# Will this change to a Trainium2 kernel pass its check?

The kernel runs 4 model parts in a row (eva02, gmlpl, whispd, pythia410) on the 8 cores of one Trainium2 chip. It is written with Tile and Bass and kept as a source tree under src/, which a build step joins into one file. The check builds it, runs it in the instruction-level simulator with the race detector on, and compares the outputs with a reference. The source before the change passes.

## The change

~~~diff
--- a/src/eva02/own.py
+++ b/src/eva02/own.py
@@ -33,24 +33,31 @@
     t = s.pool(env.nc.gpsimd.tensor_tensor(out=w.xo[:], in0=w.x1[:], in1=high(w.x1), op=Alu.subtract))
     s.keep(t, w.x1, w.xo)
 def seed_ffn(env, s, p, k, w, pair, whole):
-    eye = k.ident[:w.own, :w.own]
-    seeds = [(k.ones[:, :w.own], p.brow[1])] + [(eye, high(w.x1)), (eye, w.xo)] * whole
-    t = seed_rows(env, s, env.arena.pair(pair, 512, w.own), seeds)
+    eye = k.ident[:32, :32]
+    seeds = [(k.ones[:, :32], p.brow[1])] + [(eye, high(w.x1)), (eye, w.xo)] * whole
+    t = seed_rows(env, s, env.arena.pair(pair, 512, 32), seeds)
     s.keep(t, p.brow[1], k.ones, env.arena.pairs[pair])
     if whole:
         s.keep(t, w.x1, w.xo, k.ident)
 def sum_ffn(env, s, k, w, pair):
-    ps = env.arena.pair(pair, 512, w.own)
-    ticks = add_rows(env, s, k, ps, w.land, w.n, 16)
+    ps = env.arena.pair(pair, 512, 32)
+    ticks = add_rows(env, s, k, ps, w.land, 2, 16)
     s.keep(ticks[-1], w.land, k.picks[16][0])
     return ps, ticks
-def add_residual(env, s, w, ps, ticks, pair):
+def add_residual(env, s, w, pair, ticks, rows=slice(0, 32)):
     for h in range(2):
         cols = slice(h * 512, (h + 1) * 512)
         wait(env.nc.vector, ticks[h])
-        t = s.dve(env.nc.vector.tensor_tensor(out=w.out[:, cols], in0=ps[:, h, :], in1=w.x1[:, cols], op=Alu.add))
+        t = s.dve(env.nc.vector.tensor_tensor(out=w.out[rows, cols], in0=env.arena.pair(pair)[rows, h, :], in1=w.x1[rows, cols], op=Alu.add))
     s.keep(t, w.out, w.x1, env.arena.pairs[pair])
     return t
+def rest(env, s, p, k, w, pair):
+    rows = slice(32, 48)
+    ps = env.arena.pair(pair)[rows]
+    seed_rows(env, s, ps, [(k.ones[:, :16], p.brow[1])])
+    ticks = add_rows(env, s, k, ps, w.land[:, 2:3, :], 1, 16)
+    s.keep(ticks[-1], w.land, k.picks[16][0], p.brow[1], k.ones)
+    add_residual(env, s, w, pair, ticks, rows)
 def copy_out(env, s, w, ps, ready, pair):
     for h in range(2):
         wait(env.nc.scalar, ready[h])
--- a/src/eva02/pieces.py
+++ b/src/eva02/pieces.py
@@ -7,9 +7,12 @@
     def down(self, fill):
         for j in range(c.FFK):
             fill.add(lambda s, bank, j=j: self.turn_hidden(s, bank, j))
-        for i in range(self.w.n):
+        for i in range(self.w.n - 1):
             for h in range(2):
                 fill.add(lambda s, bank, i=i, h=h: self.down_half(s, bank, i, h), needs=i + h == 0)
+    def rest(self, fill):
+        for h in range(2):
+            fill.add(lambda s, bank, h=h: self.down_half(s, bank, self.w.n - 1, h))
     def turn_hidden(self, s, bank, j):
         nc, p, w = self.nc, self.p, self.w
         ps = self.env.arena.bank16(bank, w.n * 128, c.FFW)
--- a/src/eva02/steps.py
+++ b/src/eva02/steps.py
@@ -146,8 +146,11 @@
         else:
             own.seed_ffn(env, s, p, k, w, pair, False)
             ps, ticks = own.sum_ffn(env, s, k, w, pair)
-            done = own.add_residual(env, s, w, ps, ticks, pair)
+            done = own.add_residual(env, s, w, pair, ticks)
             norm.stats(s, w.out[:].rearrange("p (h n) -> p h n", h=2), [done, None], w.out)
+def finish_rest(env, k, p, pair):
+    with Section(env, "eva_out_rest") as s:
+        own.rest(env, s, p, k, p.w["b"], pair)
 def store(env, w):
     for i in w.slots:
         t = c.ORDER[i]
--- a/src/gmlpl/steps.py
+++ b/src/gmlpl/steps.py
@@ -43,7 +43,8 @@
         done = between(s)
         warm(env, s, k, 3)
         wait(env.nc.tensor, done)
-        env.fill.put(s, 4, (7, 3, 2))
+        env.fill.put(s, 3, (7, 3, 2))
+        warm(env, s, k, 1)
         normed = spatial.norm_gate(env, s, p, w, mv)
         mixed = spatial.mix(env, s, p, k, w, (4, 5, 6), normed, ps_done)
         s.keep(mixed, pairs[2], pairs[3], w.u)
--- a/src/schedule.py
+++ b/src/schedule.py
@@ -44,7 +44,6 @@
     eva.project(env, k, e, pipe)
     Source(env, w, k, env.fill)
     eload.third(env, e, stream)
-    wload.ffn_weights(env, w, stream)
     with meet(env, "a", ea.land[:]) as m:
         eva.attend(env, pipe, 4, turn_over=True)
         m.scatter(ea.part[:], a=16)
@@ -73,6 +72,7 @@
         m.scatter(ea.part[:], a=16)
     eva.gate_and_seeds(env, k, e, 1)
     gload.wout(env, g, stream, after=eb.ht)
+    wload.ffn_weights(env, w, stream)
     with meet(env, "a", ga.rows[:], env.y0[0:2]) as m:
         eva.finish(env, k, e, "a", 1, OwnNorm(env, ga))
         m.gather(ga.xn[:], SPREAD, a=16)
@@ -93,8 +93,9 @@
     wload.output_weights(env, w, stream, "o", after=ga.st_all)
     gmlp.project_main(env, k, g, "a")
     eva.collect_hidden(env, k, e, "b")
-    EvaPieces(env, e, k, eb).down(env.fill)
-    with meet(env, "a", w.land[:, 0, :], ga.land[:], w.xb[:], env.y1[0:2], eb.land[:], w.mg[:]) as m:
+    down = EvaPieces(env, e, k, eb)
+    down.down(env.fill)
+    with meet(env, "a", w.land[:, 0, :], ga.land[:], w.xb[:], env.y1[0:2], eb.land[:, 0:2, :], w.mg[:]) as m:
         gmlp.mix(env, k, g, lambda s: normalize(env, s, eb, None))
         m.scatter(g.part3[:], whisp.TO_OWNERS, a=wc.OWN)
         gmlp.partials(env, k, g)
@@ -106,7 +107,7 @@
         m.gather(ga.out[:], TO_DRAM, a=16)
         pload.keys(env, q, stream, pcache.CHUNKS[:3], after=w.xb)
         whisp.self_norm(env, k, w)
-        m.scatter(eb.part[:], a=16)
+        m.scatter(eb.part[:, 0:2, :], a=16)
         whisp.self_attend(env, k, w)
         m.gather(w.mix[:], STATS)
     enter = Enter(env, g, k, gb)
@@ -131,9 +132,11 @@
     eva.columns(env, k, q.cols)
     pythia.turn_keys(env, k, q, pcache.CHUNKS[:3])
     pcache.clear(env, q)
-    with meet(env, "a", w.land[:, 0, :], w.y[:]) as m:
+    down.rest(env.fill)
+    with meet(env, "a", w.land[:, 0, :], eb.land[:, 2:3, :], w.y[:]) as m:
         whisp.feed_forward(env, k, w)
         m.scatter(w.pd[:], whisp.TO_OWNERS, a=wc.OWN)
+        m.scatter(eb.part[:, 2:3, :], a=16)
         whisp.seed_finish(env, k, w)
         gmlp.norm_gate(env, k, g, "b")
         pythia.turn_keys(env, k, q, pcache.CHUNKS[3:], (4, 5), (0, 1, 2))
@@ -141,6 +144,7 @@
         m.gather(w.y2own[:], whisp.TO_ALL)
     pload.values(env, q, stream, 0, after=w.y)
     pload.values(env, q, stream, 1)
+    eva.finish_rest(env, k, e, 1)
     pcache.tables(env, q)
     GmlpPieces(env, g, k, gb).output(env.fill)
     eva.pieces(env, 3)
--- a/src/whispd/enter.py
+++ b/src/whispd/enter.py
@@ -10,7 +10,6 @@
     nc = env.nc
     ps = env.arena.pair(pair, 384, c.OWN)
     seed_rows(env, s, ps, [(k.ones[:, :c.OWN], bias), (k.ident[:c.OWN, :c.OWN], p.x0)])
-    env.fill.put(s, 1)
     ticks = add_rows(env, s, k, ps, p.land, 1, c.OWN)
     s.keep(ticks[-1], p.land, p.x0, bias, k.picks[c.OWN][0], k.ident, k.ones)
     wait(nc.vector, ticks[0])
--- a/src/whispd/steps.py
+++ b/src/whispd/steps.py
@@ -75,7 +75,7 @@
         s.keep(s.now("pe"), p.xn)
         prime(env, s, k, Act.Gelu_apprx_tanh)
         hid = ffn.up(env, s, p, (0, 1, 2), ready)
-        warm(env, s, k, 1)
+        env.fill.put(s, 2, (7, 6))
         ffn.down_partial(env, s, p, 2, hid, ready)
         s.keep(hid, env.arena.pairs[0], env.arena.pairs[1])
 def seed_finish(env, k, p):
~~~

## Review

The diff splits the second-half eva feed-forward over two meetings and adds down.rest and eva.finish_rest in src/schedule.py. Which statements stand between the first meeting, down.rest and finish_rest, and which loads or clears run between them?

~~~text
$ cat -n src/schedule.py | sed -n '84,163p'
84	        gmlp.ahead(env, k, g)
85	        eva.finish_last(env, last)
86	        m.gather(eb.st_rows[:], STATS)
87	    with meet(env, "a", ga.st_all[:]) as m:
88	        gmlp.project_in(env, k, g, "a", main=False)
89	        m.gather(ga.st_rows[:], STATS)
90	    wenter.residual_rows(env, w)
91	    eva.store(env, ea)
92	    pload.down(env, q, stream, 0)
93	    wload.output_weights(env, w, stream, "o", after=ga.st_all)
94	    gmlp.project_main(env, k, g, "a")
95	    eva.collect_hidden(env, k, e, "b")
96	    EvaPieces(env, e, k, eb).down(env.fill)
97	    with meet(env, "a", w.land[:, 0, :], ga.land[:], w.xb[:], env.y1[0:2], eb.land[:], w.mg[:]) as m:
98	        gmlp.mix(env, k, g, lambda s: normalize(env, s, eb, None))
99	        m.scatter(g.part3[:], whisp.TO_OWNERS, a=wc.OWN)
100	        gmlp.partials(env, k, g)
101	        m.scatter(ga.part[:], a=16)
102	        whisp.enter_rows(env, k, w, g.bout, 1)
103	        m.gather(w.y1[:], whisp.TO_ALL)
104	        eva.pieces(env, 2, (7, 5))
105	        gmlp.finish(env, k, g, "a", ea.out, 1)
106	        m.gather(ga.out[:], TO_DRAM, a=16)
107	        pload.keys(env, q, stream, pcache.CHUNKS[:3], after=w.xb)
108	        whisp.self_norm(env, k, w)
109	        m.scatter(eb.part[:], a=16)
110	        whisp.self_attend(env, k, w)
111	        m.gather(w.mix[:], STATS)
112	    enter = Enter(env, g, k, gb)
113	    with meet(env, "a", gb.rows[:], w.pays[:]) as m:
114	        norm = OwnNorm(env, gb)
115	        eva.finish(env, k, e, "b", 2, norm)
116	        whisp.cross_enter(env, k, w, lambda s: norm.apply(s, eb.out, None))
117	        m.gather(gb.xn[:], SPREAD, a=16)
118	        whisp.cross_attend(env, k, w)
119	        m.scatter(w.pay[:], "R (S a) n -> S a R n", a=wc.OWN)
120	    wload.output_weights(env, w, stream, "co", after=w.mixt)
121	    pload.keys(env, q, stream, pcache.CHUNKS[3:])
122	    with meet(env, "a", w.xn[:], gb.st_all[:]) as m:
123	        whisp.join(env, k, w, enter)
124	        pload.attention_weights(env, q, stream, after=w.fm)
125	        pload.down(env, q, stream, 1)
126	        m.gather(w.xn2[:], whisp.TO_ALL)
127	        m.gather(gb.st_rows[:], STATS)
128	    pload.up(env, q, stream, after=w.xn)
129	    pload.bias_rows(env, q, stream)
130	    gmlp.store(env, ga)
131	    eva.columns(env, k, q.cols)
132	    pythia.turn_keys(env, k, q, pcache.CHUNKS[:3])
133	    pcache.clear(env, q)
134	    with meet(env, "a", w.land[:, 0, :], w.y[:]) as m:
135	        whisp.feed_forward(env, k, w)
136	        m.scatter(w.pd[:], whisp.TO_OWNERS, a=wc.OWN)
137	        whisp.seed_finish(env, k, w)
138	        gmlp.norm_gate(env, k, g, "b")
139	        pythia.turn_keys(env, k, q, pcache.CHUNKS[3:], (4, 5), (0, 1, 2))
140	        whisp.finish(env, k, w)
141	        m.gather(w.y2own[:], whisp.TO_ALL)
142	    pload.values(env, q, stream, 0, after=w.y)
143	    pload.values(env, q, stream, 1)
144	    pcache.tables(env, q)
145	    GmlpPieces(env, g, k, gb).output(env.fill)
146	    eva.pieces(env, 3)
147	    with meet(env, "a", gb.land[:], env.y0[2:5], q.land[:, 0, :], env.y1[2:4], q.y[:]) as m:
148	        pythia.tokens(env, k, q, w.y)
149	        eva.pieces(env, len(env.fill.left))
150	        m.scatter(gb.part[:], a=16)
151	        m.gather(eb.out[:], TO_DRAM, a=16)
152	        pythia.attend(env, k, q)
153	        m.scatter(q.part[:], whisp.TO_OWNERS, a=pc.OWN)
154	        whisp.store(env, w)
155	        eva.store(env, eb)
156	        gmlp.finish(env, k, g, "b", eb.out, 2)
157	        m.gather(gb.out[:], TO_DRAM, a=16)
158	        pythia.finish(env, k, q)
159	        m.gather(q.yown[:], whisp.TO_ALL)
160	    gmlp.store(env, gb)
161	    pythia.store(env, q)
162	def run(tc, ins, outs):
163	    env = Env(tc, ins, outs, ZONES)
~~~

Lines 112 to 119 show eva.finish for b between the first meeting and the one at line 134, ahead of which the diff puts down.rest, with OwnNorm on gb, while gb.xn gathers before finish_rest. In src/eva02/steps.py, named by the diff, what does finish read of w.out, and over which rows?

~~~text
$ cat -n src/eva02/steps.py | sed -n '95,174p'
95	def gate(env, k, p, wave, slots, pair_of):
96	    with Section(env, f"eva_gate_{wave}") as s:
97	        gate_slots(env, s, k, p, p.w[wave], slots, pair_of)
98	def gate_and_seeds(env, k, p, pair):
99	    with Section(env, "eva_gate_b") as s:
100	        env.fill.put(s, 1)
101	        gate_slots(env, s, k, p, p.w["b"], [0], extra=lambda: own.seed_ffn(env, s, p, k, p.w["a"], pair, True))
102	def gate_last(env, last):
103	    with Section(env, "eva_gate_last") as s:
104	        last.start(s)
105	        env.rank_on(env.nc.vector)
106	        env.fill.put(s, len(env.fill.left))
107	def finish_last(env, last):
108	    with Section(env, "eva_gate_out") as s:
109	        last.finish(s)
110	def gate_and_sums(env, k, p, pair):
111	    w = p.w["b"]
112	    with Section(env, "eva_gate_a") as s:
113	        gate_slots(env, s, k, p, p.w["a"], range(2), beside=lambda: own.seed_attention(env, s, p, k, w, pair))
114	        s.keep(own.sum_attention(env, s, k, w, pair), env.arena.pairs[pair])
115	def down(env, k, p, wave, slots=None, idle=0):
116	    w, pairs = p.w[wave], env.arena.pairs
117	    slots = range(w.n) if slots is None else slots
118	    with Section(env, f"eva_down_{wave}") as s:
119	        warm(env, s, k, idle)
120	        ready = None
121	        if 0 in slots:
122	            ps_done, mv = shared_stats.collect(env, s, k, w.st_all, w.mv, w.n, 6, c.EPS)
123	            s.keep(ps_done, pairs[3])
124	            env.fill.put(s, 2)
125	            ready = ffn.norm_hidden(env, s, p, k, w, mv, (4, 5, 6), ps_done)
126	            s.keep(s.now("act"), p.cols2.cols)
127	        used = {}
128	        for i in slots:
129	            used[i] = ffn.down_slot(env, s, p, w, i, i % 2, ready, used.get(i - 2))
130	def collect_hidden(env, k, p, wave):
131	    w = p.w[wave]
132	    with Section(env, f"eva_norm_{wave}") as s:
133	        done, mv = shared_stats.collect(env, s, k, w.st_all, w.mv, w.n, 6, c.EPS)
134	        s.keep(done, env.arena.pairs[3])
135	        s.keep(mv, w.mv)
136	        warm(env, s, k, 4)
137	def finish(env, k, p, wave, pair, norm, idle=0):
138	    w = p.w[wave]
139	    with Section(env, f"eva_out_{wave}") as s:
140	        warm(env, s, k, idle)
141	        if wave == "a":
142	            env.fill.put(s, 1)
143	            ps, ticks = own.sum_ffn(env, s, k, w, pair)
144	            done = own.copy_out(env, s, w, ps, norm.stats(s, ps, ticks, env.arena.pairs[pair]), pair)
145	            norm.apply(s, w.out, done)
146	        else:
147	            own.seed_ffn(env, s, p, k, w, pair, False)
148	            ps, ticks = own.sum_ffn(env, s, k, w, pair)
149	            done = own.add_residual(env, s, w, ps, ticks, pair)
150	            norm.stats(s, w.out[:].rearrange("p (h n) -> p h n", h=2), [done, None], w.out)
151	def store(env, w):
152	    for i in w.slots:
153	        t = c.ORDER[i]
154	        env.nc.sync.dma_start(out=env.outs[0][t * 128:(t + 1) * 128, :], in_=env.y0[i])
~~~

Line 150 hands the whole w.out[:] to norm.stats after add_residual; whether rows beyond those written by then are read depends on norm.stats and on how many rows eb.out holds. Where are out, land, part, own, n and the waves placed in src/eva02, and how large is each?

~~~text
$ grep -rnE '\bout\b|land|part\b|\.own\b|ORDER|lhs|hidden|waves?\b|SLOTS|scratch|Zone|zone|live|free|tile\(' src/eva02/plan.py
9:        self.x = [t(f"e_x{i}", [128, c.D]) for i in range(c.SLOTS)]
10:        self.xn = [t(f"e_xn{i}", [128, c.D]) for i in range(c.SLOTS)]
13:        self.cs = t("e_cs", [128, 2, c.SLOTS, 32])
14:        self.csx = t("e_csx", [128, 2, c.SLOTS, 128])
18:        self.ln1 = [NormBuffers(a["front"], f"e_ln1_{i}", 128, c.D, k.power) for i in range(c.SLOTS)]
29:        env.main_free = a["main"].at
37:        self.v = t("e_v", [128, c.SLOTS, c.COLS])
46:    def __init__(self, env, zone, k, w):
47:        t, n, own = zone.take, len(c.WAVES[w]), c.own_rows(w)
48:        self.name, self.slots, self.own, self.n = w, c.WAVES[w], own, n
49:        self.land = t(f"e_land_{w}", [128, n, c.D])
52:        self.part = t(f"e_part_{w}", [128, n, c.D])
59:        self.ln = NormBuffers(zone, f"e_ln2_{w}", own, c.D, k.power)
66:        self.out = env.arena["link"].take(f"e_out_{w}", [own, c.D])
~~~

The grep showed land, part and out at lines 49, 52 and 66 of src/eva02/plan.py, with out of own rows from c.own_rows and taken from the link zone. In which zones and at which offsets do land, part, hid and x1 of wave b lie, and where does main_free begin?

~~~text
$ cat -n src/eva02/plan.py | sed -n '1,75p'
1	from src.common.arena import F32
2	from src.common.columns import Columns
3	from src.common.norm import NormBuffers, STATS
4	from src.eva02 import config as c
5	class Plan:
6	    def __init__(self, env, k):
7	        a, s = env.arena, env.src
8	        t = a["front"].take
9	        self.x = [t(f"e_x{i}", [128, c.D]) for i in range(c.SLOTS)]
10	        self.xn = [t(f"e_xn{i}", [128, c.D]) for i in range(c.SLOTS)]
11	        self.ht = t("e_ht", [128, c.KT, c.TOKENS])
12	        self.wk, self.wq, self.wv = (t(f"e_w{n}", [128, c.KT, c.COLS]) for n in "kqv")
13	        self.cs = t("e_cs", [128, 2, c.SLOTS, 32])
14	        self.csx = t("e_csx", [128, 2, c.SLOTS, 128])
15	        self.ga16 = t("e_ga16", [128, 2, c.KT])
16	        self.ga = t("e_ga", [128, 2, c.KT], F32)
17	        self.raw = t("e_rawk", [128, c.TOKENS])
18	        self.ln1 = [NormBuffers(a["front"], f"e_ln1_{i}", 128, c.D, k.power) for i in range(c.SLOTS)]
19	        self.turnsin = [t("e_turnsin0", [128, c.TOKENS])]
20	        a["front"].rewind()
21	        self.wgu = t("e_wgu", [128, c.KT, 2, c.FF])
22	        self.wdown = t("e_wdown", [c.FFW, c.FFK, c.D])
23	        t = a["main"].take
24	        self.brow = [None, t("e_brow1", [1, c.D])]
25	        self.bgu = t("e_bgu", [1, 2, c.FF])
26	        self.silu = [t(f"e_silu{i}", [128, c.FF]) for i in range(2)]
27	        vec = [(n, s("eva02_" + n), 128) for n in ("g_m", "b_m")] + [(n, s("eva02_" + n), c.FFW) for n in ("g_hid", "b_hid")]
28	        self.cols2 = Columns(env, a["main"], "e2", 6, vec)
29	        env.main_free = a["main"].at
30	        self.brow[0] = t("e_brow0", [1, c.D])
31	        self.cos = t("e_cos", [128, c.TOKENS])
32	        self.sin = t("e_sin", [128, c.TOKENS])
33	        self.rot = t("e_rot", [128, 128])
34	        self.turnsin.append(t("e_turnsin1", [128, 384]))
35	        self.bq8 = t("e_bq8", [128, 1], F32)
36	        self.kk = t("e_kk", [128, c.TOKENS])
37	        self.v = t("e_v", [128, c.SLOTS, c.COLS])
38	        self.neg = [t(f"e_neg{i}", [128, 1], F32) for i in range(2)]
39	        self.sum = [t(f"e_sum{i}", [128, 1], F32) for i in range(2)]
40	        self.p = [t(f"e_p{i}", [128, c.TOKENS]) for i in range(2)]
41	        self.pt = [t(f"e_pt{i}", [128, c.TOKENS]) for i in range(2)]
42	        self.wo = t("e_wo", [128, c.D])
43	        self.w = {w: Wave(env, a["wave_" + w], k, w) for w in c.WAVES}
44	        self.cols = Columns(env, a["main"], "e", 6, [(n, s("eva02_" + n), 128) for n in ("b_q", "b_k", "b_v")])
45	class Wave:
46	    def __init__(self, env, zone, k, w):
47	        t, n, own = zone.take, len(c.WAVES[w]), c.own_rows(w)
48	        self.name, self.slots, self.own, self.n = w, c.WAVES[w], own, n
49	        self.land = t(f"e_land_{w}", [128, n, c.D])
50	        self.rows = t(f"e_rows_{w}", [128, n, c.D])
51	        self.ht = t(f"e_ht2_{w}", [128, c.KT, n * 128])
52	        self.part = t(f"e_part_{w}", [128, n, c.D])
53	        self.raw = t(f"e_raw_{w}", [128, n * 128])
54	        self.q = t(f"e_q_{w}", [128, n * 128])
55	        self.mixt = t(f"e_mixt_{w}", [128, n * 128])
56	        self.xo = t(f"e_xo_{w}", [own, c.D])
57	        self.x1 = t(f"e_x1_{w}", [own, c.D], F32)
58	        self.xn = t(f"e_xn2_{w}", [own, c.D])
59	        self.ln = NormBuffers(zone, f"e_ln2_{w}", own, c.D, k.power)
60	        self.hid = t(f"e_hid_{w}", [128, n, c.FF])
61	        self.hst = t(f"e_hst_{w}", [128, n, STATS], F32)
62	        self.st_rows = t(f"e_str_{w}", [n * STATS, 128], F32)
63	        self.st_all = t(f"e_sta_{w}", [n * STATS, 8, 128], F32)
64	        self.mv = t(f"e_mv_{w}", [128, n, 2], F32)
65	        self.hidt = t(f"e_hidt_{w}", [c.FFW, c.FFK, n * 128])
66	        self.out = env.arena["link"].take(f"e_out_{w}", [own, c.D])
~~~

Lines 47 to 66 put land, part, hidt, x1 of wave b into its zone and out into link; line 22 puts wdown into front, and line 24 puts brow1 below main_free. Which plans share these zones, from which point, and where are OwnNorm, the wave_b zone and own_rows defined?

~~~text
$ grep -rnE 'wave_b|main_free|rewind|ZONES|a\["front"\]|arena\["|\.at\b|class OwnNorm|def own_rows|^WAVES|^ORDER|^FFK|^FFW|^SLOTS|class NormBuffers' src
src/gmlpl/config.py:10:WAVES = {"a": (0, 1), "b": (2, 3)}
src/gmlpl/output.py:22:def own_rows(env, s, p, k, w, x, pair):
src/gmlpl/plan.py:9:        t = a["front"].take
src/gmlpl/plan.py:10:        env.gmlp_weights = a["front"].at
src/gmlpl/plan.py:13:        at = a["front"].at
src/gmlpl/plan.py:15:        env.gmlp_positions = at, a["front"].at
src/gmlpl/plan.py:29:            a["wave_" + w].rewind()
src/gmlpl/enter.py:3:class OwnNorm:
src/schedule.py:32:ZONES = (("const", 1792), ("front", 43520), ("main", 22528), ("wave_a", 33920), ("wave_b", 44288), ("side", 58496), ("link", 8192))
src/schedule.py:33:ORDERED = {mybir.EngineType.PE, mybir.EngineType.Activation, mybir.EngineType.DVE, mybir.EngineType.Pool}
src/schedule.py:163:    env = Env(tc, ins, outs, ZONES)
src/schedule.py:168:        k = Constants(env, env.arena["const"])
src/schedule.py:171:        env.block_diagonal = env.arena["wave_a"].end - 9216
src/common/norm.py:10:class NormBuffers:
src/common/arena.py:9:        self.nc, self.name, self.start, self.end, self.at, self.high = nc, name, start, end, start, start
src/common/arena.py:15:        assert self.at + size <= self.end, f"zone {self.name}: {name} needs {size} bytes, {self.end - self.at} left"
src/common/arena.py:16:        tensor = self.nc.alloc_sbuf_tensor_at(name, list(shape), dtype, offset=self.at)
src/common/arena.py:17:        self.at += size
src/common/arena.py:18:        self.high = max(self.high, self.at)
src/common/arena.py:20:    def rewind(self, to=None):
src/common/arena.py:21:        self.at = self.start if to is None else to
src/whispd/plan.py:11:        env.whisp_kept = a["side"].at
src/whispd/plan.py:15:        at = a["side"].at
src/whispd/plan.py:18:        env.whisp_source = at, a["side"].at
src/whispd/plan.py:23:        at = a["side"].at
src/whispd/plan.py:26:        a["side"].rewind(at)
src/whispd/plan.py:29:        at = env.whisp_outputs = a["side"].at
src/whispd/plan.py:32:        end = a["side"].at
src/whispd/plan.py:33:        a["side"].rewind(at)
src/whispd/plan.py:36:        assert a["side"].at == end
src/whispd/plan.py:45:        zone = env.arena["main"]
src/whispd/plan.py:46:        zone.rewind(env.main_free)
src/whispd/plan.py:48:        at = zone.at
src/whispd/plan.py:50:        zone.rewind(at)
src/whispd/plan.py:52:        zone.rewind(at)
src/whispd/plan.py:56:        at = zone.at
src/whispd/plan.py:58:        env.whisp_y = at, zone.at
src/whispd/plan.py:59:        zone.rewind(at)
src/whispd/plan.py:76:        zone = env.arena["wave_a"]
src/whispd/plan.py:78:        zone.rewind(start)
(73 lines in all)
~~~

Line 29 of src/gmlpl/plan.py rewinds wave_b, where e_land_b, e_part_b, e_x1_b and e_hidt_b now live longer, and own_rows of eva was not among the lines printed. Which gmlp tiles lie on wave_b, and at which sizes?

~~~text
$ cat -n src/gmlpl/plan.py | sed -n '1,70p'
1	from concourse import bass
2	from src.common.arena import F32
3	from src.common.columns import Columns
4	from src.common.norm import NormBuffers, STATS
5	from src.gmlpl import config as c
6	class Plan:
7	    def __init__(self, env, k):
8	        a, s = env.arena, env.src
9	        t = a["front"].take
10	        env.gmlp_weights = a["front"].at
11	        self.win = t("g_win", [128, c.KT, 2, c.CH])
12	        self.wout = t("g_wout", [128, c.CK, c.D])
13	        at = a["front"].at
14	        self.wpos = t("g_wpos", [128, c.TILES, c.TOKENS])
15	        env.gmlp_positions = at, a["front"].at
16	        self.wt = t("g_wt", [128, c.TILES, c.TOKENS])
17	        self.gs = t("g_gs", [128, c.CH])
18	        self.bs = t("g_bs", [128, c.CH])
19	        self.v = [t(f"g_v{i}", [128, c.CH]) for i in range(c.TILES)]
20	        t = a["link"].take
21	        self.bv = t("g_bv", [1, c.CH])
22	        self.bpos = t("g_bpos", [1, c.TOKENS])
23	        self.bout = t("g_bout", [1, c.D])
24	        me = env.rank_on(env.nc.sync)
25	        vec = [(n, s("gmlpl_" + n + "0"), 128) for n in ("g_a", "b_a")]
26	        vec += [("b_u", env.ins["gmlpl_b_in0"][bass.ds(me * c.CH, c.CH)], 128)]
27	        self.cols = Columns(env, a["link"], "g", 6, vec)
28	        for w in c.WAVES:
29	            a["wave_" + w].rewind()
30	        self.w = {w: Wave(env, a["wave_" + w], k, w) for w in c.WAVES}
31	        self.part3 = a["wave_a"].take("g_part3", [96, c.D])
32	class Wave:
33	    def __init__(self, env, zone, k, w):
34	        t, n = zone.take, len(c.WAVES[w])
35	        self.name, self.tiles, self.n = w, c.WAVES[w], n
36	        self.tokens = slice(self.tiles[0] * 128, self.tiles[-1] * 128 + 128)
37	        self.part = t(f"g_part_{w}", [128, n, c.D])
38	        self.xn = t(f"g_xn_{w}", [c.OWN, c.D])
39	        self.out = t(f"g_out_{w}", [c.OWN, c.D])
40	        self.ln = NormBuffers(zone, f"g_ln_{w}", c.OWN, c.D, k.power)
41	        self.rows = t(f"g_rows_{w}", [128, n, c.D])
42	        self.ht = t(f"g_ht_{w}", [128, c.KT, n * 128])
43	        self.land = t(f"g_land_{w}", [128, n, c.D])
44	        self.u = t(f"g_u_{w}", [128, c.CK, n * 128])
45	        self.vst = t(f"g_vst_{w}", [128, n, STATS], F32)
46	        self.st_rows = t(f"g_str_{w}", [n * STATS, 128], F32)
47	        self.st_all = t(f"g_sta_{w}", [n * STATS, 8, 128], F32)
48	        self.mv = t(f"g_mv_{w}", [128, n, 2], F32)
~~~

The read showed g_part_b, g_xn_b, g_out_b, rows, ht, land and u stacked from the start of wave_b, so g_xn_b and g_u_b may lie on e_land_b and e_part_b, and e_hidt_b lies last. Which constants size them, and which other tiles or loads stand on wave_b or on e_wdown, as pload.down in src/schedule.py may?

~~~text
$ grep -rnE 'wave_b|wdown|def down\(|^(FF|FFW|FFK|CK|CH|KT|OWN|D|STATS)(,| =)|take\(.*down|f"\{name\}|def own_rows|rewind\(.*(end|wave|front)|^WAVES' src
src/gmlpl/config.py:2:D = 768
src/gmlpl/config.py:3:KT = D // 128
src/gmlpl/config.py:4:CH = 384
src/gmlpl/config.py:5:CK = CH // 128
src/gmlpl/config.py:10:WAVES = {"a": (0, 1), "b": (2, 3)}
src/gmlpl/config.py:11:OWN = 32
src/gmlpl/output.py:22:def own_rows(env, s, p, k, w, x, pair):
src/schedule.py:32:ZONES = (("const", 1792), ("front", 43520), ("main", 22528), ("wave_a", 33920), ("wave_b", 44288), ("side", 58496), ("link", 8192))
src/common/norm.py:4:STATS = 6
src/common/norm.py:15:        self.st = zone.take(f"{name}_st", [rows, parts, STATS], F32)
src/common/norm.py:16:        self.mv = zone.take(f"{name}_mv", [rows, 2], F32)
src/common/exchange.py:5:STATS = "R p f -> S p R f"
src/whispd/config.py:3:D = 768
src/whispd/config.py:4:KT = D // 128
src/whispd/config.py:7:OWN = 12
src/whispd/config.py:14:FF = 384
src/whispd/plan.py:14:        self.wdown = t("w_wdown", [128, c.FK, c.D])
src/whispd/enter.py:9:def own_rows(env, s, p, k, bias, pair):
src/whispd/block.py:46:        t = s.dve(nc.vector.tensor_scalar(out=dst[g][:, :src.shape[-1]], in0=src, scalar1=p.cols(f"{name}{g}"), scalar2=scale, op0=Alu.add, op1=Alu.mult))
src/whispd/ffn.py:26:            mm = nc.tensor.matmul(ps[:, h, :], lhsT=p.hid[:, m, :], rhs=p.wdown[:, m, h * 384:(h + 1) * 384], start=m == 0, stop=m == c.FK - 1)
src/whispd/ffn.py:32:    s.keep(ticks[-1], p.hid, p.wdown)
src/whispd/load.py:18:    stream.load([(p.wup, p.wup[:], by_k(env, "up"))], [(p.wdown, p.wdown[:], by_k(env, "down"))], after=after)
src/pythia410/config.py:2:D = 1024
src/pythia410/config.py:3:KT = D // 128
src/pythia410/config.py:5:OWN = 6
src/pythia410/config.py:10:FF = 512
src/pythia410/output.py:22:def down(env, s, p, pair, h, ready, free=None):
src/pythia410/output.py:27:        nc.tensor.matmul(ps[:, h, :], lhsT=p.hid[:, m, :], rhs=p.wdown[h][:, m, :], start=m == 0, stop=False)
src/pythia410/output.py:37:    s.keep(ticks[1], p.hid, *p.wdown, p.mixt, p.wo)
src/pythia410/plan.py:17:        self.wdown = [None, a["front"].take("p_wdown1", [128, c.FK, c.D // 2])]
src/pythia410/plan.py:20:        self.wdown[0] = a["front"].take("p_wdown0", [128, c.FK, c.D // 2])
src/pythia410/load.py:17:def down(env, p, stream, h, after=None):
src/pythia410/load.py:18:    stream.load([(p.wdown[h], p.wdown[h][:], by_k(env, "down")[:, :, h * 512:(h + 1) * 512])], after=after)
src/eva02/config.py:4:D = 1024
src/eva02/config.py:5:KT = D // 128
src/eva02/config.py:9:FF = 336
src/eva02/config.py:10:FFK, FFW = 3, 112
src/eva02/config.py:12:WAVES = {"a": (0, 1), "b": (2, 3, 4)}
src/eva02/config.py:21:def own_rows(wave):
src/eva02/plan.py:22:        self.wdown = t("e_wdown", [c.FFW, c.FFK, c.D])
(48 lines in all)
~~~

The grep gave the sizing constants, and showed p_wdown1 at line 17 of src/pythia410/plan.py on the front zone that holds e_wdown, loaded by down at src/pythia410/load.py line 17. At which offset does p_wdown1 start, and does it reach e_wdown, which the moved down_half reads as src/eva02/plan.py line 22 suggests?

~~~text
$ cat -n src/pythia410/plan.py | sed -n '1,72p'
1	from src.common.arena import F32
2	from src.common.columns import Columns
3	from src.common.norm import NormBuffers
4	from src.pythia410 import config as c
5	class Plan:
6	    def __init__(self, env, k):
7	        a, s = env.arena, env.src
8	        zone = a["wave_a"]
9	        zone.rewind()
10	        self.kt = zone.take("p_kt", [128, c.B, c.KEYS])
11	        self.kc = [zone.take(f"p_kc{i}", [128, c.CHUNK, c.COLS]) for i in range(c.B // c.CHUNK)]
12	        assert zone.at <= env.block_diagonal
13	        zone.rewind(env.block_diagonal)
14	        self.qd = zone.take("p_qd", [128, c.B, 2 * c.B])
15	        a["front"].rewind()
16	        self.vc = [a["front"].take(f"p_vc{i}", [128, n, c.COLS]) for i, n in enumerate(c.SPLIT)]
17	        self.wdown = [None, a["front"].take("p_wdown1", [128, c.FK, c.D // 2])]
18	        assert a["front"].at <= env.gmlp_weights
19	        a["front"].rewind(env.gmlp_positions[0])
20	        self.wdown[0] = a["front"].take("p_wdown0", [128, c.FK, c.D // 2])
21	        assert a["front"].at <= env.gmlp_positions[1]
22	        zone = a["side"]
23	        zone.rewind()
24	        t = zone.take
25	        self.wqkv = t("p_wqkv", [128, c.KT, 3, c.COLS])
26	        self.wo = t("p_wo", [128, c.D])
27	        self.bqkv = t("p_bqkv", [1, 3, c.COLS])
28	        self.cs = t("p_cs", [c.B, 2, c.ROT])
29	        self.tab = t("p_tab", [c.B, 2, 4, c.ROT])
30	        self.ha = t("p_ha", [128, c.KT, c.B])
31	        self.hm = t("p_hm", [128, c.KT, c.B])
32	        vec = [(n, s("pythia410_" + n), 128) for n in ("g_a", "b_a", "g_m", "b_m", "b_up")]
33	        self.cols = Columns(env, zone, "p", 6, vec)
34	        assert zone.at <= env.whisp_kept
35	        zone.rewind(env.whisp_source[0])
36	        self.brow = [t(f"p_brow{i}", [1, c.D]) for i in range(2)]
37	        assert zone.at <= env.whisp_source[1]
38	        zone.rewind(env.whisp_outputs)
39	        self.wup = t("p_wup", [128, c.KT, c.FF])
40	        self.hid = t("p_hid", [128, c.FK, c.B])
41	        zone = a["main"]
42	        zone.rewind(env.main_free)
43	        t = zone.take
44	        self.part = t("p_part", [c.B, c.D])
45	        self.land = t("p_land", [c.B, 1, c.D])
46	        assert zone.at <= env.whisp_y[0]
47	        zone.rewind(env.whisp_y[1])
48	        self.x = t("p_x", [c.B, c.D])
49	        self.xn = t("p_xn", [c.B, c.D])
50	        self.ln = NormBuffers(zone, "p_ln", c.B, c.D, k.power)
51	        self.rt = t("p_rt", [c.B, 4, 4, c.ROT], F32)
52	        self.qkv = t("p_qkv", [c.B, 3, c.COLS])
53	        self.vt = t("p_vt", [128, c.B])
54	        self.neg = t("p_neg", [2 * c.B, 1], F32)
55	        self.sum = t("p_sum", [2 * c.B, 1], F32)
56	        self.p = t("p_p", [2 * c.B, c.KEYS])
57	        self.pt = t("p_pt", [128, 2 * c.B])
58	        self.pn = t("p_pn", [1, 2 * c.B])
59	        self.new = t("p_new", [128, c.B], F32)
60	        self.mixt = t("p_mixt", [128, c.B])
61	        self.yown = t("p_yown", [c.OWN, c.D])
62	        self.y = t("p_y", [c.B, c.D])
~~~

Lines 15 to 18 stack p_vc and then p_wdown1 from the start of front, below gmlp_weights, which would meet e_wdown after e_wgu, but the start needs c.SPLIT and c.COLS, which those lines do not show. Which values have SPLIT, COLS, B and FK in src/pythia410/config.py?

~~~text
$ grep -rnE = src/pythia410/config.py
1:ALL8 = ("core_a", "core_b", "hbm")
2:D = 1024
3:KT = D // 128
4:B = 48
5:OWN = 6
6:HD = 64
7:COLS = 128
8:PAST = 128
9:KEYS = PAST + 1
10:FF = 512
11:FK = FF // 128
12:ROT = 8
13:EPS = 1e-5
14:CHUNK = 8
15:SPLIT = (40, 8)
16:SHARDS = {
~~~

The schedule lines already printed build pload.down for half 1 at line 125, ahead of the new down.rest before line 134, and src/pythia410/load.py line 18 hands it to stream.load. How do stream.load and keep order a load against readers, and is a later reader of the same bytes refused or unguarded?

~~~text
$ grep -rnE 'def load\(|def keep\(|class Stream|def guard|def release|def take\(|def put\(|def claim|overlap|self\.busy|class Fill|BF16 =|dtype=' src
src/common/warm.py:17:class Fill:
src/common/warm.py:24:    def put(self, s, n=1, banks=(BANK,), hold=False):
src/common/section.py:55:    def keep(self, ticks, *tensors):
src/common/arena.py:10:    def take(self, name, shape, dtype=BF16):
src/common/stream.py:2:class Stream:
src/common/stream.py:8:    def load(self, *groups, queue="sp", after=None):
src/build.py:158:def load(name):
src/eva02/attention.py:21:    def take(self):
~~~

SPLIT of 40 and 8 with COLS 128 and two bytes puts p_wdown1 at 12288 to 16384 of front, inside e_wdown at 10752 to 16896, and the last grep placed load at line 8 of src/common/stream.py and keep at line 55 of src/common/section.py. On what does load wait before it writes?

~~~text
$ cat -n src/common/stream.py | sed -n '1,45p'
1	RING = 12
2	class Stream:
3	    def __init__(self, env, ring=RING):
4	        self.env = env
5	        self.sems = [env.tc.alloc_semaphore(f"load_{i}") for i in range(ring)]
6	        self.next = 0
7	        self.queues = {"sp": env.nc.sync, "act": env.nc.scalar}
8	    def load(self, *groups, queue="sp", after=None):
9	        issue = self.queues[queue]
10	        done = {}
11	        with self.env.tc.tile_critical(name="load", done=done):
12	            if after is not None:
13	                issue.keepalive_nop([issue.lower_ap(after[:])])
14	            for group in groups:
15	                sem = self.sems[self.next % len(self.sems)]
16	                self.next += 1
17	                count = 0
18	                for _, out, src in group:
19	                    issue.dma_start(out=out, in_=src).then_inc(sem, 16)
20	                    count += 16
21	                done[(sem, count)] = list({id(t): t[:] for t, _, _ in group}.values())
22	                if after is not None:
23	                    done[(sem, count)].append(after[:])
24	                    after = None
~~~

Line 13 of src/common/stream.py waits on after, and lines 11 and 21 leave the rest to tile_critical, so those lines alone do not show how p_wdown1 is ordered against e_wdown. Does the library report reads of unwritten or other tensors' memory, and does it track overlap by bytes?

~~~text
$ grep -rnE '[Uu]ninit|stale|other tensor|another tensor|different tensor|no longer|[Oo]verlap.*(tensor|alias|byte|memloc|sbuf)|alias.*(overlap|bytes)|poison|(raise|error).*([Dd]ata race|[Uu]nwritten)' lib/concourse
(library or docs, not printed)
~~~

The last grep showed check_uninitialized_reads on by default at line 176 of lib/concourse/timeline_sim.py, and did not show whether Tile tracks overlap by bytes. Will the check report a bad read? Stats rows 32 to 47 at line 150 and the race between load and late reader stay open.

## Verdict

1. The change moves the two down_half pieces of wave b's third slot from before line 97 to down.rest, before the meeting at line 134 of src/schedule.py, so it reads e_wdown later, likely in whisp.feed_forward.
2. Front starts with e_wgu, 8*2*336*2 = 10752 bytes, then e_wdown, 3*1024*2 = 6144, so 10752 to 16896. src/pythia410/plan.py lines 15 to 17 rewind front: p_vc takes (40+8)*128*2 = 12288, and p_wdown1 takes 4*512*2 = 4096, so 12288 to 16384, inside e_wdown.
3. Line 125 loads p_wdown1. Before, e_wdown's down pieces were queued at line 96 and scattered at line 109, ahead of the load. Now the last two pieces come after line 125. An ordering wait would only make them read p_wdown1's bytes, and no line read restores e_wdown. This weighs most: a read of another tensor's memory.
4. Line 150 of src/eva02/steps.py still takes stats of w.out[:] after add_residual wrote rows 0 to 31. Whether OwnNorm narrows that to 32 rows was not read; open, and it would be a bad read too.
5. On wave_b, e_land_b's third part (4096 to 6144) meets g_xn_b (3072 to 4608) and g_out_b (4608 to 6144). g_xn_b is gathered at line 117, g_out_b likely written at line 156; their waits were not read, so open.
6. Pieces in the fill, bank order, and a race if Tile does not track overlap by bytes: open, weighed below step 3.

Forecast: bad read.

## The check

~~~text
tile_stack_eva02_gmlpl_whispd_pythia410.py: 50 modules, 2734 lines
E   concourse.bass_interp.WorkerFailure: Worker process crashed during simulation: 3 (exit code 1), 4 (exit code 1), 5 (exit code 1), 6 (exit code 1), 7 (exit code 1), 8 (exit code 1)
E   Worker 3 raised RuntimeError: Attempt to read data for sbuf tensor timed_kernel/e_wdown_147 (id: 49) accessed memory that's potentially conflicting with
E     - timed_kernel/p_wdown1_327 (debug: Some(OpDebugInfo(OpDebugInfoData { op_name: None, tensorizer_id: None, filename: Some("tile_stack_eva02_gmlpl_whispd_pythia410.py"), lineno: Some(103), bass_funcname: Some("common_arena__Zone.take"), kernel_name: Some("test_tile_stack_eva02_gmlpl_whispd_pythia410:timed_kernel"), 
E    [len(self.mem_ids) = 259]
E   caused by RuntimeError: in instruction I-2917: OpDebugInfo(OpDebugInfoData { op_name: None, tensorizer_id: None, filename: Some("tile_stack_eva02_gmlpl_whispd_pythia410.py"), lineno: Some(699), bass_funcname: Some("eva02_pieces__Pieces.down_half"), kernel_name: Some("test_tile_stack_eva02_gmlpl_whispd_pythia410:timed_kernel"), 
E   (The other workers' errors are in this exception's `raised`, and on stderr.)
1 failed
~~~

## Finding the cause

The message names e_wdown read in down_half against p_wdown1, so the first hazard fired on bytes last written through p_wdown1. Where is every use of wdown and of the load that fills it, and where do the fill's puts and adds stand, so that a later place for the load can be chosen?

~~~text
$ grep -rnE 'wdown|pload\.|fill\.(put|add|left)|\.rest\(|finish_rest' src
src/gmlpl/steps.py:46:        env.fill.put(s, 3, (7, 3, 2))
src/gmlpl/pieces.py:10:            env.fill.add(lambda s, bank, kt=kt: self.turn(s, bank, kt))
src/gmlpl/pieces.py:12:            env.fill.add(lambda s, bank, i=i: self.gate(s, bank, i), needs=i == 0)
src/gmlpl/pieces.py:14:            env.fill.add(lambda s, bank, m=m: self.main(s, bank, m))
src/gmlpl/pieces.py:68:            fill.add(lambda s, bank, m=m: self.mix(s, bank, m))
src/gmlpl/pieces.py:71:                fill.add(lambda s, bank, i=i, h=h: self.partial(s, bank, i, h), needs=i + h == 0)
src/schedule.py:92:    pload.down(env, q, stream, 0)
src/schedule.py:108:        pload.keys(env, q, stream, pcache.CHUNKS[:3], after=w.xb)
src/schedule.py:122:    pload.keys(env, q, stream, pcache.CHUNKS[3:])
src/schedule.py:125:        pload.attention_weights(env, q, stream, after=w.fm)
src/schedule.py:126:        pload.down(env, q, stream, 1)
src/schedule.py:129:    pload.up(env, q, stream, after=w.xn)
src/schedule.py:130:    pload.bias_rows(env, q, stream)
src/schedule.py:135:    down.rest(env.fill)
src/schedule.py:145:    pload.values(env, q, stream, 0, after=w.y)
src/schedule.py:146:    pload.values(env, q, stream, 1)
src/schedule.py:147:    eva.finish_rest(env, k, e, 1)
src/schedule.py:153:        eva.pieces(env, len(env.fill.left))
src/whispd/source.py:8:            fill.add(lambda s, bank, kt=kt: self.turn(s, bank, kt))
src/whispd/source.py:11:                fill.add(lambda s, bank, g=g, h=h: self.keys(s, bank, g, h), needs=g + h == 0)
src/whispd/source.py:13:            fill.add(lambda s, bank, i=i: self.values(s, bank, i))
src/whispd/plan.py:14:        self.wdown = t("w_wdown", [128, c.FK, c.D])
src/whispd/steps.py:19:        env.fill.put(s, len(env.fill.left), (7, 5))
src/whispd/steps.py:54:        env.fill.put(s, 2, (7, 6))
src/whispd/steps.py:60:            env.fill.put(s, 2, (7, 6))
src/whispd/steps.py:66:        env.fill.put(s, len(env.fill.left), (6, 7))
src/whispd/steps.py:78:        env.fill.put(s, 2, (7, 6))
src/whispd/ffn.py:26:            mm = nc.tensor.matmul(ps[:, h, :], lhsT=p.hid[:, m, :], rhs=p.wdown[:, m, h * 384:(h + 1) * 384], start=m == 0, stop=m == c.FK - 1)
src/whispd/ffn.py:32:    s.keep(ticks[-1], p.hid, p.wdown)
src/whispd/load.py:18:    stream.load([(p.wup, p.wup[:], by_k(env, "up"))], [(p.wdown, p.wdown[:], by_k(env, "down"))], after=after)
src/whispd/cross_attention.py:18:    env.fill.put(s, 1, hold=True)
src/pythia410/output.py:27:        nc.tensor.matmul(ps[:, h, :], lhsT=p.hid[:, m, :], rhs=p.wdown[h][:, m, :], start=m == 0, stop=False)
src/pythia410/output.py:37:    s.keep(ticks[1], p.hid, *p.wdown, p.mixt, p.wo)
src/pythia410/plan.py:17:        self.wdown = [None, a["front"].take("p_wdown1", [128, c.FK, c.D // 2])]
src/pythia410/plan.py:20:        self.wdown[0] = a["front"].take("p_wdown0", [128, c.FK, c.D // 2])
src/pythia410/steps.py:12:        env.fill.put(s, 2) or warm(env, s, k, 8)
src/pythia410/steps.py:15:        env.fill.put(s, 1) or warm(env, s, k, 2)
src/pythia410/attention.py:14:    env.fill.put(s, 1) or warm(env, s, k, 3)
src/pythia410/load.py:18:    stream.load([(p.wdown[h], p.wdown[h][:], by_k(env, "down")[:, :, h * 512:(h + 1) * 512])], after=after)
src/eva02/plan.py:22:        self.wdown = t("e_wdown", [c.FFW, c.FFK, c.D])
(61 lines in all)
~~~

The grep showed p_wdown1 read in src/pythia410/output.py line 27, after line 126 of src/schedule.py loads it, and the put of two pieces at src/whispd/steps.py line 78. The rows 32 to 47 of eb.out at line 150 were left open: over which rows does OwnNorm in src/gmlpl/enter.py take its stats and apply?

~~~text
$ cat -n src/gmlpl/enter.py | sed -n '1,50p'
1	from src.common.norm import row_apply, row_stats
2	from src.gmlpl import config as c
3	class OwnNorm:
4	    def __init__(self, env, w):
5	        self.env, self.w = env, w
6	    def stats(self, s, sums, ticks, home):
7	        sums = [(sums[:c.OWN, 0, :], ticks[0]), (sums[:c.OWN, 1, :c.D - 512], ticks[1])]
8	        self.section, self.ready = s, row_stats(self.env, s, self.w.ln, sums, c.EPS)
9	        s.keep(self.w.ln.read, home)
10	        return self.w.ln.read
11	    def apply(self, s, x, ready):
12	        ready = [self.ready, ready] if s is self.section else None
13	        done = row_apply(self.env, s, self.w.ln, self.w.xn[:], x[:c.OWN, :c.D], ready)
14	        s.keep(done, self.w.xn, x)
~~~

The puts are at lines 19, 54, 60, 66 and 78 of src/whispd/steps.py. Do the down pieces of line 78 run wholly inside the feed-forward section, and does anything else in the fill stand ahead of them?

~~~text
$ cat -n src/whispd/steps.py | sed -n '45,100p'
45	        s.keep(ready, p.xn)
46	        prime(env, s, k, Act.Exp)
47	        qs = heads_t(env, s, p, p.q, p.wcq, p.ht, (2, 3), "b_cq", 0.125, ready=ready)
48	        s.keep(s.now("pe"), p.wcq, p.ht)
49	        cross_attention.attend(env, s, p, k, [qs, low, ready])
50	def join(env, k, p, other):
51	    a = env.arena
52	    with Section(env, "whisp_join") as s:
53	        prime(env, s, k, Act.Exp)
54	        env.fill.put(s, 2, (7, 6))
55	        ps = a.pair(0, 384, c.OWN)
56	        mine = k.own[c.OWN][:]
57	        seed(env, k, ps, c.OWN, p.brow[1], [(mine, p.hi), (mine, p.lo)])
58	        def beside():
59	            prime(env, s, k, Act.Gelu_apprx_tanh)
60	            env.fill.put(s, 2, (7, 6))
61	        t = cross_attention.join(env, s, p, beside)
62	        u = cross_attention.turn_mix(env, s, p, k, 4, t)
63	        ticks = back(env, s, ps, p.cmixt, p.wco, u)
64	        s.keep(ticks[-1], p.cmixt, p.wco, p.brow[1], p.hi, p.lo, k.own[c.OWN], k.ones)
65	        t = norm_sum(env, s, p.ln[2], ps, ticks, p.oh, p.xn2)
66	        env.fill.put(s, len(env.fill.left), (6, 7))
67	        low = low_part(env, s, ps, p.oh, p.ol)
68	        other.out(s, 5, other.stats(s))
69	        s.keep(t, p.xn2)
70	        s.keep(low, a.pairs[0])
71	def feed_forward(env, k, p, idle=0):
72	    with Section(env, "whisp_ffn") as s:
73	        warm(env, s, k, idle)
74	        ready = turn(env, s, p, k, p.xn, p.ht, (4, 6), "g_m", "b_m", None)
75	        s.keep(s.now("pe"), p.xn)
76	        prime(env, s, k, Act.Gelu_apprx_tanh)
77	        hid = ffn.up(env, s, p, (0, 1, 2), ready)
78	        env.fill.put(s, 2, (7, 6))
79	        ffn.down_partial(env, s, p, 2, hid, ready)
80	        s.keep(hid, env.arena.pairs[0], env.arena.pairs[1])
81	def seed_finish(env, k, p):
82	    with Section(env, "whisp_seed") as s:
83	        eye = k.ident[:c.OWN, :c.OWN]
84	        t = seed_rows(env, s, env.arena.pair(0, 384, c.OWN), [(k.ones[:, :c.OWN], p.brow[2]), (eye, p.oh), (eye, p.ol)])
85	        s.keep(t, p.oh, p.ol, p.brow[2], k.ident, k.ones, env.arena.pairs[0])
86	def finish(env, k, p):
87	    nc, a = env.nc, env.arena
88	    with Section(env, "whisp_out") as s:
89	        ps = a.pair(0, 384, c.OWN)
90	        ticks = add_rows(env, s, k, ps, p.land, 1, c.OWN)
91	        s.keep(ticks[-1], p.land, k.picks[c.OWN][0])
92	        wait(nc.vector, ticks[0])
93	        x = s.dve(nc.vector.tensor_copy(p.y2own[:, 0:384], ps[:, 0, :]))
94	        wait(nc.scalar, ticks[1])
95	        y = s.act(nc.scalar.copy(p.y2own[:, 384:768], ps[:, 1, :]))
96	        s.keep([x, y], p.y2own, a.pairs[0])
97	def store(env, p):
98	    env.nc.sync.dma_start(out=env.outs[2][:, :], in_=p.y[:])
~~~

OwnNorm lines 7 and 13 narrow to 32 rows, so the reads of rows 32 to 47 are closed, and line 78 of src/whispd/steps.py puts two pieces into the feed-forward section. What does down_half in src/eva02/pieces.py keep and wait on, so that a later write of p_wdown1 is ordered behind it?

~~~text
$ cat -n src/eva02/pieces.py | sed -n '1,50p'
1	from concourse.mybir import ActivationFunctionType as Act
2	from src.common.section import wait
3	from src.eva02 import config as c
4	class Pieces:
5	    def __init__(self, env, p, k, w):
6	        self.env, self.nc, self.p, self.k, self.w = env, env.nc, p, k, w
7	    def down(self, fill):
8	        for j in range(c.FFK):
9	            fill.add(lambda s, bank, j=j: self.turn_hidden(s, bank, j))
10	        for i in range(self.w.n - 1):
11	            for h in range(2):
12	                fill.add(lambda s, bank, i=i, h=h: self.down_half(s, bank, i, h), needs=i + h == 0)
13	    def rest(self, fill):
14	        for h in range(2):
15	            fill.add(lambda s, bank, h=h: self.down_half(s, bank, self.w.n - 1, h))
16	    def turn_hidden(self, s, bank, j):
17	        nc, p, w = self.nc, self.p, self.w
18	        ps = self.env.arena.bank16(bank, w.n * 128, c.FFW)
19	        for i in range(w.n):
20	            tr = nc.tensor.transpose(ps[:, i * 128:(i + 1) * 128], w.hid[:, i, j * c.FFW:(j + 1) * c.FFW], self.k.ident[:])
21	        t = s.pe(tr)
22	        yield
23	        wait(nc.scalar, t)
24	        u = s.act(nc.scalar.activation(out=w.hidt[:, j, :], in_=ps, func=Act.Identity, scale=p.cols2("g_hid", j), bias=p.cols2("b_hid", j)))
25	        s.keep(t, w.hid, self.k.ident)
26	        s.keep(u, w.hidt, p.cols2.cols)
27	        return u
28	    def down_half(self, s, bank, i, h):
29	        nc, p, w, cols = self.nc, self.p, self.w, slice(h * 512, (h + 1) * 512)
30	        ps = self.env.arena.bank(bank)
31	        for j in range(c.FFK):
32	            mm = nc.tensor.matmul(ps, lhsT=w.hidt[:, j, i * 128:(i + 1) * 128], rhs=p.wdown[:, j, cols], start=j == 0, stop=j == c.FFK - 1)
33	        t = s.pe(mm)
34	        yield
35	        wait(nc.scalar, t)
36	        u = s.act(nc.scalar.copy(w.part[:, i, cols], ps))
37	        s.keep(t, w.hidt, p.wdown)
38	        s.keep(u, w.part)
39	        return u
~~~

The placing of the load also depends on how Section hands kept tensors to Tile. In src/common/section.py, around line 55, does keep register e_wdown as used until its tick, so that a load built after the section waits for that tick?

~~~text
$ cat -n src/common/section.py | sed -n '1,75p'
1	from collections import namedtuple
2	Tick = namedtuple("Tick", "line n")
3	class Line:
4	    def __init__(self, tc, name, step=1):
5	        self.sem, self.step, self.n = tc.alloc_semaphore(name), step, 0
6	    def mark(self, inst):
7	        inst.then_inc(self.sem, self.step)
8	        self.n += self.step
9	        return Tick(self, self.n)
10	    @property
11	    def now(self):
12	        return Tick(self, self.n)
13	def flat(ticks):
14	    for t in ticks:
15	        if isinstance(t, (list, tuple)) and not isinstance(t, Tick):
16	            yield from flat(t)
17	        elif t is not None:
18	            yield t
19	def wait(engine, *ticks):
20	    top = {}
21	    for t in flat(ticks):
22	        if t.n > top.get(t.line, 0):
23	            top[t.line] = t.n
24	    for line, n in top.items():
25	        engine.wait_ge(line.sem, n)
26	class Section:
27	    def __init__(self, env, name):
28	        self.env, self.name, self.done = env, name, {}
29	        self.lines, self.kept, self.used, self.primed = env.lines, {}, {}, None
30	    def __enter__(self):
31	        for line in self.lines.values():
32	            line.n = 0
33	        self.guard = self.env.tc.tile_critical(name=self.name, done=self.done)
34	        self.guard.__enter__()
35	        return self
36	    def __exit__(self, *error):
37	        if error[0] is None:
38	            self.env.fill.settle(self)
39	            for (_, line), (tensor, n) in self.kept.items():
40	                self.done.setdefault((line.sem, n), []).append(tensor[:])
41	            for line in self.lines.values():
42	                if line.n:
43	                    self.done.setdefault((line.sem, line.n), [])
44	        return self.guard.__exit__(*error)
45	    def pe(self, inst):
46	        return self.lines["pe"].mark(inst)
47	    def act(self, inst):
48	        return self.lines["act"].mark(inst)
49	    def dve(self, inst):
50	        return self.lines["dve"].mark(inst)
51	    def pool(self, inst):
52	        return self.lines["pool"].mark(inst)
53	    def now(self, name):
54	        return self.lines[name].now
55	    def keep(self, ticks, *tensors):
56	        for tick in flat([ticks]):
57	            for tensor in tensors:
58	                key = tensor.name, tick.line
59	                if tick.n > self.kept.get(key, (None, 0))[1]:
60	                    self.kept[key] = tensor, tick.n
~~~

The load of p_wdown1 shares the sp queue with pload.values, called at lines 145 and 146 of src/schedule.py. How do values, up, bias_rows and the others in src/pythia410/load.py use after, and which place suits the moved load?

~~~text
$ cat -n src/pythia410/load.py | sed -n '1,45p'
1	from src.pythia410 import config as c
2	def rows(tile, past, first, n):
3	    return [(tile, tile[:, :, h * c.HD:(h + 1) * c.HD], past[first:first + n, h].rearrange("b s e -> s b e")) for h in range(2)]
4	def keys(env, p, stream, chunks, after=None):
5	    stream.load(*[rows(p.kc[i], env.src("pythia410_k_past"), i * c.CHUNK, c.CHUNK) for i in chunks], after=after)
6	def values(env, p, stream, part, after=None):
7	    stream.load(rows(p.vc[part], env.src("pythia410_v_past"), part * c.SPLIT[0], c.SPLIT[part]), after=after)
8	def by_k(env, n):
9	    return env.src("pythia410_w_" + n).rearrange("(k p) n -> p k n", p=128)
10	def attention_weights(env, p, stream, after=None):
11	    s = env.src
12	    small = p.cols.loads() + [(p.cs, p.cs[:, i, :], env.ins["pythia410_" + n][0].partition_broadcast(c.B)) for i, n in enumerate(("cos", "sin"))]
13	    small += [(p.bqkv, p.bqkv[:, i, :], s("pythia410_b_" + n).unsqueeze(0)) for i, n in enumerate(("q", "k", "v"))]
14	    stream.load(small, [(p.wqkv, p.wqkv[:, :, i, :], by_k(env, n)) for i, n in enumerate(("q", "k", "v"))], [(p.wo, p.wo[:], s("pythia410_w_o"))], after=after)
15	def up(env, p, stream, after=None):
16	    stream.load([(p.wup, p.wup[:], by_k(env, "up"))], after=after)
17	def down(env, p, stream, h, after=None):
18	    stream.load([(p.wdown[h], p.wdown[h][:], by_k(env, "down")[:, :, h * 512:(h + 1) * 512])], after=after)
19	def bias_rows(env, p, stream):
20	    stream.load([(p.brow[i], p.brow[i][:], env.src("pythia410_b_" + n).unsqueeze(0)) for i, n in enumerate(("o", "down"))])
~~~

Line 37 of src/eva02/pieces.py keeps e_wdown until its pe tick, lines 39 and 40 of src/common/section.py hand that to Tile, and values at line 145 of src/schedule.py waits for w.y on the same queue. Does the kernel pass once p_wdown1 is loaded after the values?

The message names e_wdown read in down_half while its bytes were last written through p_wdown1. p_wdown1 lies at 12288 to 16384 of front (src/pythia410/plan.py lines 15 to 17), inside e_wdown at 10752 to 16896 (src/eva02/plan.py lines 21 and 22). src/schedule.py loads p_wdown1 at line 126. Before the change the six down_half pieces were queued ahead of the scatter of eb.part, which came before that load. The change drops the third slot from down and queues it by down.rest at line 135, and line 78 of src/whispd/steps.py runs it in whisp_ffn, after the load. The split in down and rest set it off, since the load stayed at its old place.

~~~diff
--- a/src/schedule.py
+++ b/src/schedule.py
@@ -123,7 +123,6 @@
     with meet(env, "a", w.xn[:], gb.st_all[:]) as m:
         whisp.join(env, k, w, enter)
         pload.attention_weights(env, q, stream, after=w.fm)
-        pload.down(env, q, stream, 1)
         m.gather(w.xn2[:], whisp.TO_ALL)
         m.gather(gb.st_rows[:], STATS)
     pload.up(env, q, stream, after=w.xn)
@@ -144,6 +143,7 @@
         m.gather(w.y2own[:], whisp.TO_ALL)
     pload.values(env, q, stream, 0, after=w.y)
     pload.values(env, q, stream, 1)
+    pload.down(env, q, stream, 1)
     eva.finish_rest(env, k, e, 1)
     pcache.tables(env, q)
     GmlpPieces(env, g, k, gb).output(env.fill)
~~~

The kernel likely passes: the two late down_half pieces read e_wdown before any load reaches its bytes, and p_wdown1 arrives after the values and ahead of its reader in src/pythia410/output.py. If a second fault shows, it is likely in finish_rest or in the landing of the third part of e_land_b.

~~~text
tile_stack_eva02_gmlpl_whispd_pythia410.py: 50 modules, 2734 lines
Relative error of output 0 in the simulator: 5.331e-03
Relative error of output 1 in the simulator: 6.434e-03
Relative error of output 2 in the simulator: 7.829e-03
Relative error of output 3 in the simulator: 8.282e-03
1 passed
~~~

The fix was run again with one part left out at a time (lines of the changed kernel):
- src/schedule.py:126: needed; without it: E   concourse.bass_interp.WorkerFailure: Worker process crashed during simulation: 1 (exit code 1), 2 (exit code 1), 3 (exit code 1), 4 (exit code 1), 5 (exit code 1), 6 (exit code 1), 8 (exit code 1)
- src/schedule.py:147: needed; without it: E   concourse.bass_interp.WorkerFailure: Worker process crashed during simulation: 1 (exit code 1), 2 (exit code 1), 3 (exit code 1), 4 (exit code 1), 5 (exit code 1), 6 (exit code 1), 7 (exit code 1)

## Why

In src/eva02/plan.py e_wdown lies at bytes 10752 to 16896 of front; lines 15 to 17 of src/pythia410/plan.py rewind front and put p_wdown1 at 12288 to 16384, inside it. The change queued the third slot's two down_half pieces through down.rest, at line 135 of the changed src/schedule.py, while pload.down for half 1 stayed ahead of it, at line 126. The check stopped in down_half on a read of e_wdown potentially conflicting with p_wdown1. With that load moved behind pload.values and down.rest left in place, the kernel passed; with the old load at line 126 kept as well, workers crashed again.

In these runs, the kernel failed with a load of p_wdown1 built ahead of the last down_half pieces that read e_wdown, and passed with its only load built after them.

Read before the verdict: src/schedule.py:84-163, src/eva02/steps.py:95-174, src/eva02/plan.py:1-75, src/gmlpl/plan.py:1-70, src/pythia410/plan.py:1-72, src/common/stream.py:1-45.
